# Will this change to a Trainium2 kernel pass its check?

The kernel runs 3 model parts in a row (ditl, santa, persimmon) on the 8 cores of one Trainium2 chip. It is written with Tile and Bass and kept as a source tree under src/, which a build step joins into one file. The check builds it, runs it in the instruction-level simulator with the race detector on, and compares the outputs with a reference. The source before the change passes.

## The change

~~~diff
--- a/src/common/consts.py
+++ b/src/common/consts.py
@@ -1,5 +1,5 @@
 from concourse import mybir
-from src.common.types import ADD, AX, BF16, F32, KB, P, POW
+from src.common.types import ADD, AX, BF16, F32, P, POW
 TABLE = {
     "ident": ([P, P], BF16, 0),
     "ones": ([P, P], BF16, 256),
--- a/src/common/tokens.py
+++ b/src/common/tokens.py
@@ -1,6 +1,4 @@
 from concourse import bass
-G = 48
-HALF = 384
 RUNS = [(0, 0, 48, 48), (48, 768, 16, 32), (64, 384, 48, 48), (112, 784, 16, 32)]
 def own_rows(x, pid):
     return [(p, n, x[bass.ds(pid * step + t, n), :]) for p, t, n, step in RUNS]
--- a/src/common/warm.py
+++ b/src/common/warm.py
@@ -1,9 +1,12 @@
 from src.common.section import section
+def one(env, bank):
+    c = env.consts
+    return env.nc.tensor.matmul(env.arena.bank(bank), c.ones[:], c.blocks[:].rearrange("p b f -> p (b f)"), start=True, stop=True)
 def up(env, n, bank, which=0):
-    nc, c, ps = env.nc, env.consts, env.arena.bank(bank)
+    c = env.consts
     with section(env, "warm", which) as s:
         for _ in range(n):
-            last = nc.tensor.matmul(ps, c.ones[:], c.blocks[:].rearrange("p b f -> p (b f)"), start=True, stop=True)
+            last = one(env, bank)
         s.pe.up(last)
         s.free(s.pe, c.ones, c.blocks, *env.arena.banks(bank))
 
--- a/src/common/weights.py
+++ b/src/common/weights.py
@@ -1,9 +1,6 @@
 def tiled(w, first, n, cols=None):
     part = w[first * 128 : (first + n) * 128, :] if cols is None else w[first * 128 : (first + n) * 128, cols[0] : cols[1]]
     return part.rearrange("(k p) c -> p k c", p=128)
-def interleaved(w, first, rows, per):
-    assert rows == 128 * per
-    return w[first : first + rows, :].rearrange("(p k) c -> p k c", k=per)
 def broadcast(vector, n, rows=128):
     return vector[:].unsqueeze(0).broadcast_to([rows, n])
 
--- a/src/ditl/attention.py
+++ b/src/ditl/attention.py
@@ -1,6 +1,6 @@
 from src.ditl.pipeline import Pipeline, Unit
 from src.common.section import section
-from src.common.types import AX, BF16, MUL
+from src.common.types import BF16, MUL
 from src.ditl import config as cfg
 def unit(env, m, g, h):
     nc, c, index = env.nc, env.consts, 2 * g + h
--- a/src/persimmon/config.py
+++ b/src/persimmon/config.py
@@ -1,7 +1,6 @@
-B, D, DH, HEADS, KEYS = 48, 2048, 64, 4, 128
+D, DH, HEADS = 2048, 64, 4
 EPS = 1e-5
 SCALE = 0.125
 KT = D // 128
 ROPE = 16
-GROUPS = 24
 
--- a/src/persimmon/scores.py
+++ b/src/persimmon/scores.py
@@ -1,3 +1,4 @@
+from src.common import warm
 from src.common.section import section
 from src.common.types import ADD, AX, MUL
 def run(env, m):
@@ -6,6 +7,7 @@
         done = []
         for j in range(3):
             kr, bank = env.stream.get(f"c_k{j}"), a.bank(j)
+            warm.one(env, 3)
             for g in range(8):
                 for k in range(4):
                     at = (4 * g + k) * 16
@@ -18,6 +20,6 @@
             n = s.dve.up(nc.vector.tensor_tensor(out=sel, in0=a.bank(j).rearrange("p (k n) -> p k n", n=8), in1=c.eight[:].unsqueeze(1).broadcast_to([128, 64, 8]), op=MUL))
             nc.vector.wait_ge(s.dve.sem, n)
             s.dve.up(nc.vector.tensor_reduce(out=m.s9[:, 8 * j : 8 * j + 8, 0:8], in_=sel.rearrange("p (g k) n -> p g k n", g=8), axis=AX, op=ADD))
-        s.free(s.pe, m.qm, *a.banks(0, 2))
+        s.free(s.pe, m.qm, c.ones, c.blocks, *a.banks(0, 2))
         s.free(s.dve, m.sel, m.s9, c.eight, *a.banks(0, 2))
 
--- a/src/persimmon/values.py
+++ b/src/persimmon/values.py
@@ -1,3 +1,4 @@
+from src.common import warm
 from src.common.section import section
 from src.common.types import ADD, BF16, MUL
 def run(env, m):
@@ -21,6 +22,8 @@
             if g % 8 == 7:
                 s.pe.up(last)
                 s.free(s.pe, v)
+            if g % 6 == 0:
+                warm.one(env, 3)
         k3 = s.pe.n
         nc.vector.wait_ge(s.pe.sem, k2)
         n = s.dve.up(nc.vector.reciprocal(m.rec[:], sums[:, 0:192]))
@@ -43,7 +46,7 @@
                 last = nc.tensor.matmul(out[half(h), 48 * pair : 48 * pair + 48], c.stack[:], m.u[:, at:192:4], start=True, stop=True)
         nc.scalar.wait_ge(s.pe.sem, s.pe.up(last))
         s.act.up(nc.scalar.copy(m.mix[:].rearrange("p r b -> p (r b)"), out))
-        s.free(s.pe, m.v, m.px, m.u, c.ident, c.ones, c.stack, *a.banks(0, 2))
+        s.free(s.pe, m.v, m.px, m.u, c.ident, c.ones, c.blocks, c.stack, *a.banks(0, 2))
         s.free(s.dve, m.rec, m.vp, m.u, *a.banks(0, 2))
         s.free(s.act, m.mix, *a.banks(2))
 
--- a/src/santa/config.py
+++ b/src/santa/config.py
@@ -2,6 +2,5 @@
 EPS = 1e-5
 SCALE = 0.088388348
 KT = D // 128
-OWN = 96
 HID = 8
 
~~~

## Review

The change adds tensor-engine matmuls into bank 3 in src/persimmon/scores.py and src/persimmon/values.py, and removes several names. This look asks which files stand in src/, so that the sections around the new matmuls can be found.

~~~text
$ wc -l src/*
    1 src/NAME
  206 src/build.py
   28 src/common/arena.py
    6 src/common/bias.py
   15 src/common/columns.py
   57 src/common/consts.py
    9 src/common/env.py
   36 src/common/exchange.py
   18 src/common/groups.py
   26 src/common/norm.py
   26 src/common/section.py
   37 src/common/stream.py
   17 src/common/tokens.py
   14 src/common/types.py
    8 src/common/warm.py
    8 src/common/weights.py
   58 src/ditl/attention.py
    6 src/ditl/config.py
   41 src/ditl/ffn.py
   88 src/ditl/layer.py
   38 src/ditl/ln.py
   54 src/ditl/mod.py
   36 src/ditl/out.py
   70 src/ditl/pipeline.py
   42 src/ditl/plan.py
   49 src/ditl/qkv.py
   21 src/ditl/weights.py
   23 src/main.py
    6 src/persimmon/config.py
   22 src/persimmon/keys.py
   46 src/persimmon/layer.py
   22 src/persimmon/ln.py
   15 src/persimmon/out.py
   40 src/persimmon/plan.py
   25 src/persimmon/prepare.py
   21 src/persimmon/proj.py
   51 src/persimmon/rotate.py
   22 src/persimmon/scores.py
   25 src/persimmon/softmax.py
   48 src/persimmon/values.py
   13 src/persimmon/weights.py
   68 src/santa/attention.py
    6 src/santa/config.py
   61 src/santa/ffn.py
   39 src/santa/fold.py
  131 src/santa/layer.py
   37 src/santa/ln.py
   44 src/santa/out.py
   45 src/santa/plan.py
   54 src/santa/qkv.py
   14 src/santa/weights.py
   10 src/schedule.py
 1903 total
~~~

The listing put src/persimmon/values.py at 48 lines and the change adds a matmul inside its loop. This look asks which waits, increments and banks the loop in that file uses around the new matmul.

~~~text
$ cat -n src/persimmon/values.py | sed -n '1,48p'
1	from src.common.section import section
2	from src.common.types import ADD, BF16, MUL
3	def run(env, m):
4	    nc, c, a = env.nc, env.consts, env.arena
5	    sums, o = a.bank(0), a.bank(1)
6	    turned, out = a.bank(2).bitcast(BF16)[0:64, 0:192], a.bank(3)[:, 0:96]
7	    tt, half = nc.vector.tensor_tensor, lambda i: slice(64 * i, 64 * i + 64)
8	    with section(env, "c_values", 1) as s:
9	        for h in range(4):
10	            last = nc.tensor.transpose(turned[:, 48 * h : 48 * h + 48], m.v[:, h, :], c.ident[0:48, 0:48])
11	        k = s.pe.up(last)
12	        for i in range(9):
13	            last = nc.tensor.matmul(sums[:, 0:192].rearrange("p (g n) -> p g n", n=8), c.ones[:], m.px[:, :, i, :], start=i == 0, stop=i == 8)
14	        last = nc.tensor.matmul(sums[:, 192:384].rearrange("p (g n) -> p g n", n=8), c.ones[:], m.px[:, :, 8, :], start=False, stop=True, skip_group_check=True)
15	        k2 = s.pe.up(last)
16	        for g in range(24):
17	            v = env.stream.get(f"c_v{g // 8}")
18	            for i in range(4):
19	                rhs = m.px[:, g, 2 * i : 2 * i + 2, :].rearrange("p k n -> p (k n)")
20	                last = nc.tensor.matmul(o[:, 16 * g : 16 * g + 16], v[:, g % 8, i * 128 : (i + 1) * 128], rhs, start=i == 0, stop=i == 3)
21	            if g % 8 == 7:
22	                s.pe.up(last)
23	                s.free(s.pe, v)
24	        k3 = s.pe.n
25	        nc.vector.wait_ge(s.pe.sem, k2)
26	        n = s.dve.up(nc.vector.reciprocal(m.rec[:], sums[:, 0:192]))
27	        nc.vector.wait_ge(s.dve.sem, n)
28	        n = s.dve.up(tt(out=m.vp[:], in0=sums[0:64, 192:384], in1=m.rec[0:64], op=MUL))
29	        nc.vector.wait_ge(s.dve.sem, n)
30	        by_head = lambda ap: ap.rearrange("p (h b) -> p b h", h=4)
31	        by_pair = lambda ap: ap.rearrange("p (b h) -> p b h", h=4)
32	        n = s.dve.up(tt(out=by_pair(m.vp[:]), in0=by_head(turned), in1=by_pair(m.vp[:]), op=MUL))
33	        nc.vector.wait_ge(s.pe.sem, k3)
34	        for i in range(2):
35	            src = o[half(i), 0:384].rearrange("p (g k n) -> p g k n", k=2, n=8)[:, :, i, :]
36	            s.dve.up(tt(out=m.u[half(i)].rearrange("p (g n) -> p g n", n=8), in0=src, in1=m.rec[half(i)].rearrange("p (g n) -> p g n", n=8), op=MUL))
37	        nc.vector.wait_ge(s.dve.sem, s.dve.n)
38	        n = s.dve.up(tt(out=m.u[0:64], in0=m.u[0:64], in1=m.vp[:], op=ADD))
39	        nc.tensor.wait_ge(s.dve.sem, n)
40	        for pair in range(2):
41	            for h in range(2):
42	                at = 2 * pair + h
43	                last = nc.tensor.matmul(out[half(h), 48 * pair : 48 * pair + 48], c.stack[:], m.u[:, at:192:4], start=True, stop=True)
44	        nc.scalar.wait_ge(s.pe.sem, s.pe.up(last))
45	        s.act.up(nc.scalar.copy(m.mix[:].rearrange("p r b -> p (r b)"), out))
46	        s.free(s.pe, m.v, m.px, m.u, c.ident, c.ones, c.stack, *a.banks(0, 2))
47	        s.free(s.dve, m.rec, m.vp, m.u, *a.banks(0, 2))
48	        s.free(s.act, m.mix, *a.banks(2))
~~~

The listing put src/persimmon/scores.py at 22 lines and the change adds a matmul per chunk there. This look asks which waits stand before and after that matmul and whether c is bound in the function.

~~~text
$ cat -n src/persimmon/scores.py | sed -n '1,22p'
1	from src.common.section import section
2	from src.common.types import ADD, AX, MUL
3	def run(env, m):
4	    nc, c, a = env.nc, env.consts, env.arena
5	    with section(env, "c_scores", 1) as s:
6	        done = []
7	        for j in range(3):
8	            kr, bank = env.stream.get(f"c_k{j}"), a.bank(j)
9	            for g in range(8):
10	                for k in range(4):
11	                    at = (4 * g + k) * 16
12	                    last = nc.tensor.matmul(bank[:, at : at + 16], kr[:, g, k * 128 : (k + 1) * 128], m.qm[:, 8 * j + g].rearrange("p k n -> p (k n)"), start=True, stop=True)
13	            done.append(s.pe.up(last))
14	            s.free(s.pe, kr)
15	        for j in range(3):
16	            sel = m.sel[:, 64 * j : 64 * j + 64, :]
17	            nc.vector.wait_ge(s.pe.sem, done[j])
18	            n = s.dve.up(nc.vector.tensor_tensor(out=sel, in0=a.bank(j).rearrange("p (k n) -> p k n", n=8), in1=c.eight[:].unsqueeze(1).broadcast_to([128, 64, 8]), op=MUL))
19	            nc.vector.wait_ge(s.dve.sem, n)
20	            s.dve.up(nc.vector.tensor_reduce(out=m.s9[:, 8 * j : 8 * j + 8, 0:8], in_=sel.rearrange("p (g k) n -> p g k n", g=8), axis=AX, op=ADD))
21	        s.free(s.pe, m.qm, *a.banks(0, 2))
22	        s.free(s.dve, m.sel, m.s9, c.eight, *a.banks(0, 2))
~~~

The listing put src/common/section.py at 26 lines, and the changed free lists go through it. This look asks what section and free do with the tiles and banks named in them.

~~~text
$ cat -n src/common/section.py | sed -n '1,26p'
1	from contextlib import contextmanager
2	ENGINES = ("pe", "act", "dve", "pool", "sp")
3	class Count:
4	    def __init__(self, sem):
5	        self.sem, self.n = sem, 0
6	    def up(self, inst, by=1):
7	        inst.then_inc(self.sem, by)
8	        self.n += by
9	        return self.n
10	class Section:
11	    def __init__(self, sems, done):
12	        self.done = done
13	        for name, sem in zip(ENGINES, sems):
14	            setattr(self, name, Count(sem))
15	    def free(self, count, *tensors, at=None):
16	        self.done.setdefault((count.sem, count.n if at is None else at), []).extend(t[:] for t in tensors)
17	@contextmanager
18	def section(env, name, which=0):
19	    done = {}
20	    s = Section(env.sems[which], done)
21	    with env.tc.tile_critical(name=name, done=done):
22	        yield s
23	        for e in ENGINES:
24	            c = getattr(s, e)
25	            if c.n:
26	                done.setdefault((c.sem, c.n), [])
~~~

The listing put src/common/arena.py at 28 lines, and the new matmuls write what it returns for bank 3. This look asks how bank and banks are built.

~~~text
$ cat -n src/common/arena.py | sed -n '1,28p'
1	from src.common.types import F32, KB, P
2	SLAB = 207 * KB
3	BANK = 512
4	class Arena:
5	    def __init__(self, nc, stack):
6	        self.nc = nc
7	        self.base = -(-nc.sbuf_base // 32) * 32
8	        self.slab = stack.enter_context(nc.sbuf_tensor("slab", [P, SLAB // 4], F32))
9	        assert nc.sbuf_base == self.base + SLAB
10	        pairs = [nc.alloc_psum_tensor(f"pair{i}", [P, 2, BANK], F32) for i in range(2)]
11	        self.psum = [pairs[0], pairs[0], pairs[1], pairs[1], *(nc.alloc_psum_tensor(f"bank{i}", [P, 1, BANK], F32) for i in range(4, 8))]
12	    def place(self, name, shape, dtype, at):
13	        size = 4 if dtype == F32 else 2
14	        for d in shape[1:]:
15	            size *= d
16	        assert at % 32 == 0 and at + size <= SLAB, (name, at, size)
17	        return self.nc.alloc_sbuf_tensor_at(name, list(shape), dtype, offset=self.base + at)
18	    def table(self, layer, rows):
19	        out = Table()
20	        for name, (shape, dtype, at) in rows.items():
21	            setattr(out, name, self.place(f"{layer}_{name}", shape, dtype, at))
22	        return out
23	    def bank(self, i, n=1):
24	        return self.psum[i][:, :, :] if n == 2 else self.psum[i][:, i % 2 if i < 4 else 0, :]
25	    def banks(self, *which):
26	        return list({id(self.psum[i]): self.psum[i] for i in which}.values())
27	class Table:
28	    pass
~~~

Section frees bind tensors to a semaphore count, and arena.banks(0, 2) covers the pair tensors holding banks 0 to 3. The change adds matmuls on the blocks constant to two persimmon sections. This look asks for the lines in src/ that name blocks, and for the lines that name interleaved, HALF, OWN, GROUPS, KEYS, cfg.B or tokens.G.

~~~text
$ grep -rnE 'blocks|interleaved|\bHALF\b|\bOWN\b|\bGROUPS\b|\bKEYS\b|\bcfg\.B\b|tokens\.G\b|warm\b' src
src/ditl/layer.py:1:from src.common import columns, consts, exchange, tokens, warm
src/ditl/layer.py:43:        warm.up(env, 5, 7)
src/ditl/layer.py:60:        warm.up(env, 8, 7)
src/ditl/layer.py:66:        warm.up(env, 8, 7)
src/ditl/layer.py:71:    warm.up(env, 5, 7)
src/ditl/attention.py:30:        return nc.vector.tensor_tensor(out=out, in0=src, in1=c.blocks[free : free + 64], op=MUL)
src/ditl/attention.py:57:        s.free(s.dve, m.q, m.mw, m.rec, m.mixq, c.blocks, *env.arena.banks(*range(8)))
src/common/tokens.py:3:HALF = 384
src/common/warm.py:4:    with section(env, "warm", which) as s:
src/common/warm.py:6:            last = nc.tensor.matmul(ps, c.ones[:], c.blocks[:].rearrange("p b f -> p (b f)"), start=True, stop=True)
src/common/warm.py:8:        s.free(s.pe, c.ones, c.blocks, *env.arena.banks(bank))
src/common/consts.py:6:    "blocks": ([P, 4, P], BF16, 512),
src/common/consts.py:37:            pick(out=c.blocks[lo : lo + 64, b, :], in_=c.ones[lo : lo + 64, :], pattern=[[0, P]], compare_op=eq, fill=0.0, base=-b, channel_multiplier=1)
src/common/weights.py:4:def interleaved(w, first, rows, per):
src/santa/config.py:5:OWN = 96
src/santa/layer.py:1:from src.common import exchange, warm
src/santa/layer.py:19:        warm.up(env, 6, 7)
src/santa/layer.py:35:        warm.up(env, 12, 3)
src/santa/layer.py:41:    warm.up(env, 16, 3)
src/santa/layer.py:51:    warm.up(env, 4, 3)
src/persimmon/config.py:1:B, D, DH, HEADS, KEYS = 48, 2048, 64, 4, 128
src/persimmon/config.py:6:GROUPS = 24
~~~

The hazards are bank 3 overlap, ones and blocks being overwritten, and the counts. This look asks where docs explain tile_critical and its done argument.

~~~text
$ grep -rnE tile_critical docs
(library or docs, not printed)
~~~

Bank 3 is written anew, so this look asks for the lines of src/persimmon that take a bank or banks from the arena, to see which of them lie in the pair holding bank 3.

~~~text
$ grep -rnE '\bbanks?\(|\.psum\b|section\(' src/persimmon
src/persimmon/proj.py:7:    with section(env, "c_proj", 1) as s:
src/persimmon/proj.py:9:            out = a.bank(2 + i // 2)[0:48, (i % 2) * 256 : (i % 2 + 1) * 256]
src/persimmon/proj.py:17:                src = a.bank(2 + i // 2)[0:48, 0 : 256 * rows]
src/persimmon/proj.py:20:        s.free(s.pe, m.hs, *a.banks(2))
src/persimmon/proj.py:21:        s.free(s.dve, m.qkv, m.bias, *a.banks(2))
src/persimmon/values.py:5:    sums, o = a.bank(0), a.bank(1)
src/persimmon/values.py:6:    turned, out = a.bank(2).bitcast(BF16)[0:64, 0:192], a.bank(3)[:, 0:96]
src/persimmon/values.py:8:    with section(env, "c_values", 1) as s:
src/persimmon/values.py:46:        s.free(s.pe, m.v, m.px, m.u, c.ident, c.ones, c.stack, *a.banks(0, 2))
src/persimmon/values.py:47:        s.free(s.dve, m.rec, m.vp, m.u, *a.banks(0, 2))
src/persimmon/values.py:48:        s.free(s.act, m.mix, *a.banks(2))
src/persimmon/ln.py:8:    with section(env, "c_ln") as s:
src/persimmon/ln.py:11:        ps = a.bank(0).bitcast(BF16)[:, 0 : 16 * 48]
src/persimmon/ln.py:20:        s.free(s.pe, m.xn, c.ident, *a.banks(0))
src/persimmon/ln.py:21:        s.free(s.dve, *x, m.xn, m.work, m.t, m.h, m.gb, *a.banks(0))
src/persimmon/scores.py:5:    with section(env, "c_scores", 1) as s:
src/persimmon/scores.py:8:            kr, bank = env.stream.get(f"c_k{j}"), a.bank(j)
src/persimmon/scores.py:18:            n = s.dve.up(nc.vector.tensor_tensor(out=sel, in0=a.bank(j).rearrange("p (k n) -> p k n", n=8), in1=c.eight[:].unsqueeze(1).broadcast_to([128, 64, 8]), op=MUL))
src/persimmon/scores.py:21:        s.free(s.pe, m.qm, *a.banks(0, 2))
src/persimmon/scores.py:22:        s.free(s.dve, m.sel, m.s9, c.eight, *a.banks(0, 2))
src/persimmon/rotate.py:11:    with section(env, "c_rotate") as s:
src/persimmon/rotate.py:36:    t, ps = a.bank(0).bitcast(BF16)[:, 0:192].rearrange("p (h b) -> p h b", h=4), a.bank(2)[:, 0:24]
src/persimmon/rotate.py:37:    with section(env, "c_place") as s:
src/persimmon/rotate.py:49:        s.free(s.pe, m.qd, m.newc, c.ident, c.pairs, *a.banks(0, 2))
src/persimmon/rotate.py:50:        s.free(s.dve, m.qm, m.s9, *a.banks(0, 2))
src/persimmon/rotate.py:51:        s.free(s.act, m.qm, *a.banks(0))
src/persimmon/softmax.py:8:    with section(env, "c_softmax") as s:
src/persimmon/out.py:8:    ps = a.bank(0)[0:48, 0:256]
src/persimmon/out.py:9:    with section(env, "c_out") as s:
src/persimmon/out.py:14:        s.free(s.pe, m.mixes, w, *a.banks(0))
src/persimmon/out.py:15:        s.free(s.dve, m.y, m.base, *a.banks(0))
src/persimmon/keys.py:6:    with section(env, "c_keys") as s:
src/persimmon/keys.py:20:        s.free(s.pe, c.ident, *a.banks(*banks))
src/persimmon/keys.py:21:        s.free(s.dve, *a.banks(*banks))
src/persimmon/keys.py:22:        s.free(s.act, *a.banks(*banks))
~~~

The grep of docs pointed to docs/trainium-docs/programming-models/02-tile.md lines 86 to 140 and 278 to 282 on critical sections. This look asks what a section waits for at its start and what its done argument releases at which count.

~~~text
$ cat -n docs/trainium-docs/programming-models/02-tile.md | sed -n '114,176p'
(library or docs, not printed)
~~~

The bank grep showed proj.py on banks 2 and 3 in the section c_proj. This look asks what reads bank 3 there and on which engine.

~~~text
$ cat -n src/persimmon/proj.py | sed -n '1,21p'
1	from src.common.section import section
2	from src.common.types import ADD
3	from src.persimmon import config as cfg
4	def run(env, m):
5	    nc, a = env.nc, env.arena
6	    ws = [env.stream.get(f"c_w{n}") for n in "qkv"]
7	    with section(env, "c_proj", 1) as s:
8	        for i, w in enumerate(ws):
9	            out = a.bank(2 + i // 2)[0:48, (i % 2) * 256 : (i % 2 + 1) * 256]
10	            for k in range(cfg.KT):
11	                last = nc.tensor.matmul(out, m.hs[:, k, :], w[:, k, :], start=k == 0, stop=k == cfg.KT - 1)
12	            n = s.pe.up(last)
13	            s.free(s.pe, w)
14	            if i:
15	                nc.vector.wait_ge(s.pe.sem, n)
16	                first, rows = (0, 2) if i == 1 else (2, 1)
17	                src = a.bank(2 + i // 2)[0:48, 0 : 256 * rows]
18	                dst = m.qkv[:, first : first + rows].rearrange("p i h d -> p (i h d)")
19	                s.dve.up(nc.vector.tensor_tensor(out=dst, in0=src, in1=m.bias[:, first : first + rows].rearrange("p i f -> p (i f)"), op=ADD))
20	        s.free(s.pe, m.hs, *a.banks(2))
21	        s.free(s.dve, m.qkv, m.bias, *a.banks(2))
~~~

The docs say that, in a section with done=, Tile makes a body instruction wait for earlier work on its tensors. Still open is memory over ones and blocks, bytes 256 to 1536. This look asks which rows start at an offset not based on A or T, and which placements lie outside the tables.

~~~text
$ grep -rnE '\.place\(|alloc_sbuf|sbuf_tensor|arena\.table|\], (BF16|F32), [^AT]|\b[AT] - |^[A-Z]+ = .*KB' src
src/ditl/layer.py:23:    m = env.ditl = env.arena.table("a", plan.TABLE)
src/ditl/plan.py:2:A = 4 * KB
src/common/arena.py:2:SLAB = 207 * KB
src/common/arena.py:8:        self.slab = stack.enter_context(nc.sbuf_tensor("slab", [P, SLAB // 4], F32))
src/common/arena.py:17:        return self.nc.alloc_sbuf_tensor_at(name, list(shape), dtype, offset=self.base + at)
src/common/arena.py:21:            setattr(out, name, self.place(f"{layer}_{name}", shape, dtype, at))
src/common/stream.py:2:SLOT = 8 * KB
src/common/stream.py:4:RING = 104 * KB
src/common/stream.py:5:CACHE = 80 * KB
src/common/stream.py:25:        t = self.env.arena.place(f"w_{name}", shape, BF16, at)
src/common/consts.py:4:    "ident": ([P, P], BF16, 0),
src/common/consts.py:5:    "ones": ([P, P], BF16, 256),
src/common/consts.py:6:    "blocks": ([P, 4, P], BF16, 512),
src/common/consts.py:7:    "causal": ([P, P], BF16, 1536),
src/common/consts.py:8:    "causal_t": ([P, P], BF16, 1792),
src/common/consts.py:9:    "ident32": ([P, P], F32, 2048),
src/common/consts.py:10:    "ones32": ([P, P], F32, 2560),
src/common/consts.py:11:    "minus_half": ([P, 1], F32, 3072),
src/common/consts.py:12:    "sixteen": ([P, 16], F32, 3104),
src/common/consts.py:13:    "fold": ([P, 3, 48], BF16, 3168),
src/common/consts.py:14:    "eight": ([P, 8], F32, 3456),
src/common/consts.py:15:    "first8": ([P, 8], BF16, 3488),
src/common/consts.py:16:    "stack": ([P, 64], BF16, 3520),
src/common/consts.py:17:    "pairs": ([48, 24], F32, 3648),
src/common/consts.py:18:    "unused": ([P, 1], F32, 3776),
src/common/consts.py:19:    "parity": ([48, 2], F32, 3744),
src/common/consts.py:23:    nc, c = env.nc, env.arena.table("const", TABLE)
src/santa/layer.py:8:    env.santa = env.arena.table("b", plan.TABLE)
src/santa/plan.py:2:A = 4 * KB
src/santa/plan.py:3:T = A + 196 * KB
src/persimmon/layer.py:5:    m = env.persimmon = env.arena.table("c", plan.TABLE)
src/persimmon/layer.py:33:    turns.place(env, m)
src/persimmon/plan.py:2:A = 4 * KB
src/persimmon/plan.py:3:T = A + 196 * KB
~~~

The grep for blocks, HALF, OWN, GROUPS, KEYS and interleaved showed no user of HALF, OWN, GROUPS, KEYS or interleaved besides their definitions. This look asks whether AX in ditl/attention.py, G of tokens.py, or B of the persimmon config is used or imported anywhere.

~~~text
$ grep -rnE '\bAX\b|config import|tokens import|\bG\b|cfg\.(B|KEYS|GROUPS|OWN)\b|config as cfg' src
src/ditl/mod.py:3:from src.ditl import config as cfg
src/ditl/ln.py:4:from src.ditl import config as cfg
src/ditl/attention.py:3:from src.common.types import AX, BF16, MUL
src/ditl/attention.py:4:from src.ditl import config as cfg
src/ditl/pipeline.py:1:from src.common.types import ACT, AX, BF16, MAX
src/ditl/pipeline.py:26:            self.read[i % 2] = self.maxed = s.dve.up(nc.vector.tensor_reduce(out=dst, in_=src, axis=AX, op=MAX, negate=True))
src/common/tokens.py:2:G = 48
src/common/consts.py:2:from src.common.types import ADD, AX, BF16, F32, KB, P, POW
src/common/consts.py:48:    add = lambda out, in_: nc.vector.tensor_reduce(out=out, in_=in_, axis=AX, op=ADD)
src/common/types.py:9:AX = mybir.AxisListType.X
src/santa/fold.py:4:from src.santa import config as cfg
src/santa/ln.py:4:from src.santa import config as cfg
src/santa/attention.py:2:from src.common.types import ACT, AX, BF16, MAX
src/santa/attention.py:21:        self.maxed[i] = s.dve.up(nc.vector.tensor_reduce(out=m.nm[:, i : i + 1], in_=flat, axis=AX, op=MAX, negate=True))
src/santa/ffn.py:4:from src.santa import config as cfg
src/santa/qkv.py:4:from src.santa import config as cfg
src/persimmon/proj.py:3:from src.persimmon import config as cfg
src/persimmon/ln.py:4:from src.persimmon import config as cfg
src/persimmon/scores.py:2:from src.common.types import ADD, AX, MUL
src/persimmon/scores.py:20:            s.dve.up(nc.vector.tensor_reduce(out=m.s9[:, 8 * j : 8 * j + 8, 0:8], in_=sel.rearrange("p (g k) n -> p g k n", g=8), axis=AX, op=ADD))
src/persimmon/prepare.py:3:from src.persimmon import config as cfg
src/persimmon/rotate.py:2:from src.common.types import ADD, AX, BF16, MUL, POW
src/persimmon/rotate.py:3:from src.persimmon import config as cfg
src/persimmon/rotate.py:13:        dve(s, nc.vector.tensor_reduce(out=ss, in_=by_head(t2), axis=AX, op=ADD))
src/persimmon/rotate.py:25:        dve(s, nc.vector.tensor_reduce(out=dot, in_=t2[:, 0], axis=AX, op=ADD))
src/persimmon/softmax.py:2:from src.common.types import ACT, AX, MAX, MUL, SUB
src/persimmon/softmax.py:3:from src.persimmon import config as cfg
src/persimmon/softmax.py:10:        dve(s, nc.vector.tensor_reduce(out=near[:, 0:24], in_=m.s9[:], axis=AX, op=MAX))
src/persimmon/softmax.py:12:        dve(s, nc.vector.tensor_reduce(out=best[:, 0:2], in_=turned.rearrange("p (n s) -> p n s", n=2), axis=AX, op=MAX))
src/persimmon/out.py:3:from src.persimmon import config as cfg
~~~

The greps showed the names AX, G, B, KEYS, GROUPS and OWN without a remaining user where the change drops them, and no table row outside consts.py that starts off A or T. The complete blocks grep shows consts.py line 37 as the only writer of blocks. The question now is whether the changed kernel passes.

## Verdict

1. The change adds matmuls of ones by blocks into bank 3: three in c_scores, four in c_values (g = 0, 6, 12, 18). They carry no increment and leave last untouched, so done, k2 and k3 keep their counts.
2. Bank 3 before c_scores: c_proj writes it and the vector engine reads it (proj.py 9 to 19). Lines 20 and 21 free the pair for both engines, and 02-tile.md line 153 says that in a section with done= a body instruction waits for such work. Both sections that get the matmuls already list banks(0, 2), which arena.py line 11 maps to the pairs holding banks 0 to 3.
3. Inside c_values, bank 3 takes the output at line 43, after the warm matmuls on the tensor engine. Line 33 waits for k3, counted at g = 23 after the last warm at g = 18, and line 39 makes the tensor engine wait for the vector engine. start=True overwrites. Scalar reads at line 45 after that. Turned lies in bank 2.
4. Memory: blocks is bytes 512 to 1536; other tables start at A = 4 KB or T, streams at 80 KB and 104 KB. Reads of ones and blocks are freed at the last tensor count.
5. Deadlock: the new matmuls wait for earlier work, such as that of c_proj and c_place, so no cycle shows.
6. Dropped names have no users in the greps. The heaviest risk, bank 3 overlap, is closed.

Forecast: passes.

## The check

~~~text
tile_stack_ditl_santa_persimmon.py: 50 modules, 1749 lines
Relative error of output 0 in the simulator: 2.339e-03
Relative error of output 1 in the simulator: 4.615e-03
Relative error of output 2 in the simulator: 4.877e-03
1 passed
~~~

## What the pass rests on

The check passed with relative errors near 2e-3 to 5e-3, so bank 3 held nothing live at the new matmuls. Bank 2 holds turned until the vector read in values.py. This look asks where the library names RaceCondition.

~~~text
$ grep -rnE 'RaceCondition|race_detector|detect_race' lib/concourse
(library or docs, not printed)
~~~

The new matmul now stands in src/persimmon/values.py. This look asks how its lines read in the changed kernel, and which wait stands between the vector read of turned and the loop over g.

~~~text
$ cat -n src/persimmon/values.py | sed -n '9,38p'
9	    with section(env, "c_values", 1) as s:
10	        for h in range(4):
11	            last = nc.tensor.transpose(turned[:, 48 * h : 48 * h + 48], m.v[:, h, :], c.ident[0:48, 0:48])
12	        k = s.pe.up(last)
13	        for i in range(9):
14	            last = nc.tensor.matmul(sums[:, 0:192].rearrange("p (g n) -> p g n", n=8), c.ones[:], m.px[:, :, i, :], start=i == 0, stop=i == 8)
15	        last = nc.tensor.matmul(sums[:, 192:384].rearrange("p (g n) -> p g n", n=8), c.ones[:], m.px[:, :, 8, :], start=False, stop=True, skip_group_check=True)
16	        k2 = s.pe.up(last)
17	        for g in range(24):
18	            v = env.stream.get(f"c_v{g // 8}")
19	            for i in range(4):
20	                rhs = m.px[:, g, 2 * i : 2 * i + 2, :].rearrange("p k n -> p (k n)")
21	                last = nc.tensor.matmul(o[:, 16 * g : 16 * g + 16], v[:, g % 8, i * 128 : (i + 1) * 128], rhs, start=i == 0, stop=i == 3)
22	            if g % 8 == 7:
23	                s.pe.up(last)
24	                s.free(s.pe, v)
25	            if g % 6 == 0:
26	                warm.one(env, 3)
27	        k3 = s.pe.n
28	        nc.vector.wait_ge(s.pe.sem, k2)
29	        n = s.dve.up(nc.vector.reciprocal(m.rec[:], sums[:, 0:192]))
30	        nc.vector.wait_ge(s.dve.sem, n)
31	        n = s.dve.up(tt(out=m.vp[:], in0=sums[0:64, 192:384], in1=m.rec[0:64], op=MUL))
32	        nc.vector.wait_ge(s.dve.sem, n)
33	        by_head = lambda ap: ap.rearrange("p (h b) -> p b h", h=4)
34	        by_pair = lambda ap: ap.rearrange("p (b h) -> p b h", h=4)
35	        n = s.dve.up(tt(out=by_pair(m.vp[:]), in0=by_head(turned), in1=by_pair(m.vp[:]), op=MUL))
36	        nc.vector.wait_ge(s.pe.sem, k3)
37	        for i in range(2):
38	            src = o[half(i), 0:384].rearrange("p (g k n) -> p g k n", k=2, n=8)[:, :, i, :]
~~~

The grep pointed to lib/concourse/race_detector.pyi lines 41 to 44, where RaceCondition and a PSUM bank conflict derived from it are named; it did not show the rule for two engines. In values.py the vector engine reads turned at line 35 after waits for k2 and for its own counts, and waits for k3 only at line 36. The question is what happens when the warm matmuls take the bank of turned.

The choice of bank 3 for the matmuls at line 26 of src/persimmon/values.py keeps them off banks with live data. Bank 2 holds turned, written by the transposes at line 11 and read by the vector engine at line 35. That read waits for k2, counted at line 16 before the loop over g, and is not ordered against the loop. With bank 2, the tensor engine writes the bytes of turned without an order to that read, so a data race should be reported.

~~~diff
--- a/src/persimmon/values.py
+++ b/src/persimmon/values.py
@@ -23,7 +23,7 @@
                 s.pe.up(last)
                 s.free(s.pe, v)
             if g % 6 == 0:
-                warm.one(env, 3)
+                warm.one(env, 2)
         k3 = s.pe.n
         nc.vector.wait_ge(s.pe.sem, k2)
         n = s.dve.up(nc.vector.reciprocal(m.rec[:], sums[:, 0:192]))
~~~

Data race: the race detector likely raises RaceCondition or its PSUM bank conflict in c_values, between a tensor-engine matmul write of bank 2 and the vector-engine read of turned, before any output is compared.

~~~text
tile_stack_ditl_santa_persimmon.py: 50 modules, 1749 lines
E   concourse.bass_interp.WorkerRaceCondition: Worker process crashed during simulation: 1 (exit code 1), 2 (exit code 1), 3 (exit code 1), 4 (exit code 1), 5 (exit code 1), 6 (exit code 1), 7 (exit code 1), 8 (exit code 1)
E   Worker 1 raised bass_rust.PsumBankConflict: PSUM bank conflict (core 0): DVE READ(pair1) and the earlier PE WRITE(pair1) both use PSUM bank 2, partitions 0-31, and nothing orders them: the earlier instruction is PE instruction #1989 and engine DVE is only synchronized with PE instructions through #1934. Two engines may not access one 2048-byte PSUM bank within the same 32-partition quadrant at the same time, reads included and whether or not their bytes overlap (here partitions 0-127 on PE and 0-63 on DVE): the bank is one single-ported RAM per partition and the hardware does not arbitrate. On trn2 the NEFF runs to completion and NRT reports TRAINIUM_NC_ERROR_TYPE_PSUM_COLLISION (NRT_EXEC_COMPLETED_WITH_ERR, code 1004), a colliding read can return corrupted data and a colliding Activation or DVE write is mostly dropped; measured for every pairing of a PE write, an Activation read or write and a DVE read or write in one block, clean across quadrants and across banks. Order the two with a semaphore wait, or put them on different banks. (neuron-cc's scheduler fences such pairs, in a
E   Prior Instruction I-5272 :  PE Matmult out=[dt.float32@pair1_set:[[1024, 128], [1, 512]]] in=[dt.bfloat16@timed_kernel/const_blocks_180_set:[[512, 128], [1, 512]], dt.bfloat16@timed_kernel/const_ones_179_set:[[128, 128], [1, 128]]] start_tensor_calc=True stop_tensor_calc=True tile_size=(128, 128) tile_position=(0, 0)  layer=timed_kernel
E   Current Instruction I-5323 : DVE TensorTensor wait:S[dve1]>=103 out=[dt.float32@timed_kernel/c_vp_2005_set:[[192, 64], [1, 192]]] in=[dt.bfloat16@pair1_set:[[2048, 64], [1, 48], [48, 4]], dt.float32@timed_kernel/c_vp_2005_set:[[192, 64], [1, 192]]] op=AluOpType.mult  update:S[dve1]++1 layer=timed_kernel
E   Prior WRITE AP: PhysicalAccessPattern(ap=[[1024, 128], [1, 512]], offset=0, dtype=dt.float32, dynamic_ap_info=None, memref='pair1', memsetref='pair1_set', shape_register=None, bass_ap=None)
E   Current READ AP: PhysicalAccessPattern(ap=[[2048, 64], [1, 48], [48, 4]], offset=0, dtype=dt.bfloat16, dynamic_ap_info=None, memref='pair1', memsetref='pair1_set', shape_register=None, bass_ap=None)
E   Prior Instruction Traceback:
E     File "test_sim_stack_ditl_santa_persimmon.py", line 1161, in test_tile_stack_ditl_santa_persimmon
E       _rtest()
E     File "test_sim_stack_ditl_santa_persimmon.py", line 867, in test_tile_stack_ditl_santa_persimmon
E       _ret = tile_stack_ditl_santa_persimmon_kernel(tc, ins, outs)
E     File "src/main.py:23, in tile_stack_ditl_santa_persimmon_kernel
E       schedule__run(env)
E     File "src/schedule.py:10, in schedule__run
E       santa_layer__block_0(env)
E     File "src/santa/layer.py:118, in santa_layer__block_0
E       persimmon_layer__weigh(env)
E     File "src/persimmon/layer.py:37, in persimmon_layer__weigh
E       persimmon_values__run(env, env.persimmon)
E     File "src/persimmon/values.py:26, in persimmon_values__run
E       common_warm__one(env, 2)
E     File "src/common/warm.py:4, in common_warm__one
E       return env.nc.tensor.matmul(env.arena.bank(bank), c.ones[:], c.blocks[:].rearrange("p b f -> p (b f)"), start=True, stop=True)
E   Current Instruction Traceback:
E     File "test_sim_stack_ditl_santa_persimmon.py", line 1161, in test_tile_stack_ditl_santa_persimmon
E       _rtest()
E     File "test_sim_stack_ditl_santa_persimmon.py", line 867, in test_tile_stack_ditl_santa_persimmon
E       _ret = tile_stack_ditl_santa_persimmon_kernel(tc, ins, outs)
E     File "src/main.py:23, in tile_stack_ditl_santa_persimmon_kernel
E       schedule__run(env)
E     File "src/schedule.py:10, in schedule__run
E       santa_layer__block_0(env)
E     File "src/santa/layer.py:118, in santa_layer__block_0
E       persimmon_layer__weigh(env)
E     File "src/persimmon/layer.py:37, in persimmon_layer__weigh
E       persimmon_values__run(env, env.persimmon)
E     File "src/persimmon/values.py:35, in persimmon_values__run
E       n = s.dve.up(tt(out=by_pair(m.vp[:]), in0=by_head(turned), in1=by_pair(m.vp[:]), op=common_types__MUL))
E   (The other workers' errors are in this exception's `raised`, and on stderr.)
1 failed
~~~

## Why

In src/persimmon/values.py four added matmuls write bank 3. Its other use in c_values is out, which the tensor engine writes after the g loop with start=True and the scalar engine copies after waiting for that write's count. turned lies in bank 2; the vector engine reads it after waiting for k2, counted before the g loop, so no wait orders that read against the loop's matmuls. With only the bank number changed to 2, the run raised PsumBankConflict between such a matmul and that read. This bears out the bank choice in c_values; the runs do not isolate the matmuls in scores.py, the wait before out, or the added frees. In these runs c_values held where the g-loop matmuls stayed off the bank of turned, and failed where some wrote it with no order to its read.

Read before the verdict: src/persimmon/values.py:1-48, src/persimmon/scores.py:1-22, src/common/section.py:1-26, src/common/arena.py:1-28, docs/trainium-docs/programming-models/02-tile.md:114-176, src/persimmon/proj.py:1-21.
